# Will this change to a Trainium2 kernel pass its check?

The kernel runs 3 model parts in a row (wan, longf, mobilellm) on the 8 cores of one Trainium2 chip. It is written with Tile and Bass and kept as a source tree under src/, which a build step joins into one file. The check builds it, runs it in the instruction-level simulator with the race detector on, and compares the outputs with a reference. The source before the change passes.

## The change

~~~diff
--- a/src/common/lines.py
+++ b/src/common/lines.py
@@ -29,6 +29,8 @@
             engine.dma_start(out=dst, in_=src).then_inc(sem, 16)
             entry[1] += 16
         entry[2] += [tensor, *reads]
+    def arrived(self, line, group):
+        line.engine.wait_ge(*self.groups[group][:2])
     def weights(self, name, line=None):
         stream = self.kit.stream
         slot = stream.slot(name)
--- a/src/schedule.py
+++ b/src/schedule.py
@@ -14,22 +14,17 @@
 from src.wan import weights as w_weights
 from src.wan.tokens import own, rows_of
 FIRST, LAST = w_plan.STAGES[0], m_plan.STAGES[-1]
-GROUPS_OF_LOADS = ("load_a", "load_c0", "load_x0", "load_x1", "load_b", "load_c", "load_d", "load_e", "load_f", "load_g", "load_h", "load_i", "load_j", "load_k", "load_l")
+GROUPS_OF_LOADS = ("load_a", "load_c0", "load_x0", "load_x1", "load_x2", "load_b", "load_c", "load_d", "load_e", "load_f", "load_g", "load_h", "load_i", "load_j", "load_k", "load_l")
 def begin(kit):
     sync, act = (kit.nc.sync, kit.pid_sp), (kit.nc.scalar, kit.pid_act)
     with section(kit, "loads") as s:
+        norm.load(kit, s, 0, act, sync)
         mod.load_cond(kit, s, kit.nc.sync)
         s.prefetch(1, kit.nc.scalar)
         s.prefetch(1, kit.nc.sync)
-        norm.load(kit, s, 0, act, sync)
-        norm.load(kit, s, 1, sync)
-        mod.load_vectors(kit, s, kit.nc.sync)
-        consts.load_halves(kit, s, kit.nc.sync)
-        w_bias.load(kit, s)
-        w_bias.load_gains(kit, s)
+        norm.load(kit, s, 1, act, sync)
 def late_loads(kit):
     with section(kit, "late loads") as s:
-        w_bias.load_late(kit, s, kit.nc.sync)
         s.load("load_e", kit.sb["x_own"], own(kit.sb["x_own"], kit.ins["wan_x"], kit.pid_sp))
         w_bias.load_gain(kit, s)
 def wan_layer(kit, y0):
@@ -40,6 +35,8 @@
     qkv.keys(kit)
     qkv.queries(kit)
     qkv.values(kit)
+    with section(kit, "wan bias") as s:
+        w_bias.load_late(kit, s, kit.nc.sync)
     w_attention.run(kit)
     late_loads(kit)
     mod.gates(kit)
--- a/src/wan/mod.py
+++ b/src/wan/mod.py
@@ -47,15 +47,13 @@
     s.dve.did(nc.vector.tensor_scalar(out=sb["vecs"][:, 12:24], in0=sb["vecs"][:, 12:24], scalar1=1.0, scalar2=None, op0=ALU.add))
     s.finish(s.dve, sb["vecs"], kit.ps[3])
     s.finish(s.pe, sb["vec_rows"], sb["ident"])
-def first(kit, s, between):
+def first(kit, s):
     sb, (pe, act) = kit.sb, (s.pe, s.act)
     cols, rows = kit.bank(5)[:, 0:12], kit.bank(4)[0:12, 0:128]
     pe.after(act, 1)
     partial(kit, s, ["w_mod_a0", "w_mod_a1"], 2, range(12), cols)
     pe.after(act, empty_cols(kit, act, sb["mod_a"][:], cols, (pe, pe.n)))
-    turned = turn_cols(kit, s, sb["mod_a"][:], rows)
-    between()
-    n = empty_rows(kit, act, sb["mod_a_row"][:], rows, (pe, turned))
+    n = empty_rows(kit, act, sb["mod_a_row"][:], rows, (pe, turn_cols(kit, s, sb["mod_a"][:], rows)))
     s.finish(act, sb["mod_a"], sb["mod_a_row"], kit.ps[2])
     s.finish(pe, sb["cond"], sb["ident_f"])
     return n
--- a/src/wan/norm.py
+++ b/src/wan/norm.py
@@ -3,12 +3,13 @@
 from src.common.lines import section
 from src.common.norms import moments, normalize, rsqrt, stats
 from src.common.warm import warm
-from src.wan import config as C, mod
+from src.wan import bias, config as C, mod
 from src.wan.tokens import half
-def load(kit, s, piece, *queues):
-    x = kit.sb[f"x_half{piece}"]
-    for i, (engine, pid) in enumerate(queues):
-        s.load(f"load_x{piece}", x, half(x, kit.ins["wan_x"], pid % 2, 2 * piece, 2)[i::len(queues)], engine)
+def load(kit, s, i, *queues, count=1):
+    x = kit.sb[f"x_half{i // 2}"]
+    for j, (engine, pid) in enumerate(queues):
+        parts = half(x[:, i % 2:i % 2 + count, :], kit.ins["wan_x"], pid % 2, i, count)
+        s.load(f"load_x{i}", x, parts[j::len(queues)], engine)
 def load_rope(kit, s, engine, pid):
     for name in ("cos", "sin"):
         s.load("load_d", kit.sb[name], half(kit.sb[name], kit.ins[f"wan_{name}"], pid % 2, 0, 4), engine)
@@ -36,43 +37,46 @@
             x = Measure(kit, s)
             mod.condition(kit, s)
             nc.scalar.preload_act_table_set(EXP_SET)
-            warm(kit, s, 2, 4)
-            x.root(0, x.look(0))
-            seen = x.look(1)
-            rows = mod.first(kit, s, lambda: x.root(1, seen))
+            rows = mod.first(kit, s)
+            s.sp.after(s.act, rows)
+            load(kit, s, 2, (nc.sync, kit.pid_sp), (nc.scalar, kit.pid_act), count=2)
+            mod.load_vectors(kit, s, nc.sync)
+            consts.load_halves(kit, s, nc.sync)
+            bias.load(kit, s)
+            s.prefetch(2)
             for i in range(2):
+                x.root(i, x.look(i))
                 x.divide(i)
+            s.arrived(s.pe, "load_a")
             mod.vectors(kit, s)
-            s.sp.after(s.act, rows)
-            s.prefetch(2)
+            bias.load_gains(kit, s)
             load_rope(kit, s, nc.sync, kit.pid_sp)
             s.load("load_b", sb["mem"], [(sb["mem"][:], kit.ins["wan_mem"][:, :])])
             consts.load_pick(kit, s, nc.sync, kit.pid_sp)
             s.finish(s.dve, sb["ln_stat0"], sb["x_half0"])
             s.finish(s.act, sb["ln_stat0"], sb["eps6"])
-            s.finish(s.pe, sb["heat"], kit.ps[1])
 class Turned:
     def __init__(self, kit, s):
         self.kit, self.s, self.turned, self.emptied, self.free = kit, s, {}, {}, {}
     def begin(self):
         kit, s = self.kit, self.s
         warm(kit, s, 0, 4)
-        for k in range(C.KT):
-            self.turn(0, k)
-        warm(kit, s, 0, 8)
+        for a in range(2):
+            for k in range(C.KT):
+                self.turn(0, k, (a,))
         ready = mod.apply_first(kit, s, kit.bank(1)[:, 0:24])
-        s.refill(s.act, ready, "w_o0")
+        s.refill(s.act, ready, "w_o4")
         return ready
     def bank(self, b, k):
         return 4 + k % 4 if b else 2 + k // 2
     def psum(self, b, k):
         at = 0 if b else 256 * (k % 2)
         return self.kit.bank16(self.bank(b, k))[:, at:at + 256]
-    def turn(self, b, k):
+    def turn(self, b, k, tiles=range(2)):
         kit, pe = self.kit, self.s.pe
         if self.bank(b, k) in self.free:
             pe.after(*self.free[self.bank(b, k)])
-        for a in range(2):
+        for a in tiles:
             last = kit.nc.tensor.transpose(self.psum(b, k)[:, a * 128:(a + 1) * 128], tile(kit, 2 * b + a)[:, k * 128:(k + 1) * 128], kit.sb["ident"][:])
         self.turned[b, k] = pe.did(last)
     def modulate(self, b, k, line):
--- a/src/wan/qkv.py
+++ b/src/wan/qkv.py
@@ -7,7 +7,7 @@
 KEYS, QUERIES = 0, 1
 BY_ACT = 6
 FIRST = (0, 1, 6, 7, 2, 8, 9, 3, 10, 11, 4, 5)
-AHEAD = 8
+AHEAD = 3
 def project(kit, s, name, i, psum, order=range(C.KT), step=lambda j: None):
     w = [s.weights(f"w_{name}{j}") for j in range(2)] if i == 0 else [kit.stream.get(f"w_{name}{j}") for j in range(2)]
     if name != "v":
@@ -61,26 +61,26 @@
             pe, act, dve = s.pe, s.act, s.dve
             tables = norm.rope_tables(kit, s)
             s.claim(s.pool, sb["sum_k_row"])
-            for seen, i in [(x.look(i), i) for i in (2, 3)]:
-                x.root(i, seen)
+            ready, seen = tiles.begin(), x.look(2)
+            act.after(act, ready)
+            for k in range(BY_ACT):
+                tiles.modulate(0, k, act)
+            x.root(2, seen)
+            dve.after(act, ready)
+            for k in range(BY_ACT, C.KT):
+                tiles.modulate(0, k, dve)
+            x.root(3, x.look(3))
             for i in (2, 3):
                 x.divide(i)
             divided = dve.n
-            ready = tiles.begin()
-            act.after(act, ready)
-            for k in range(BY_ACT):
-                tiles.modulate(0, k, act)
-            dve.after(act, ready)
-            for k in range(BY_ACT, C.KT):
-                tiles.modulate(0, k, dve)
             def other(j):
                 if j == 0:
                     pe.after(dve, divided)
                 tiles.turn(1, j)
                 tiles.modulate(1, j, act if j % 5 in (0, 2) else dve)
             def second(j):
-                if j < AHEAD:
-                    other(j)
+                for i in range(AHEAD if j == C.KT - 1 else 0):
+                    other(i)
             def third(j):
                 if j + AHEAD < C.KT:
                     other(j + AHEAD)
@@ -163,7 +163,7 @@
                     pe.after(act, free[1])
                 act.after(pe, project(kit, s, "v", i, p))
                 if i == 1:
-                    s.refill(pe, upto="w_o4")
+                    s.refill(pe, upto="w_cq1")
                 free[i] = act.did(nc.scalar.activation(sb["v_own"][:, i, :], p, ACT.Copy))
                 s.touch(act, 4 + i % 2)
             s.finish(act, sb["v_own"])
~~~

## Review

The diff adds arrived to src/common/lines.py, which waits on the first two entries of a load group. In that file, how does load assign a semaphore and a count to a group, and what do after, finish and the section's end do?

~~~text
$ cat -n src/common/lines.py | sed -n '1,80p'
1	from contextlib import contextmanager
2	class Line:
3	    def __init__(self, engine, sem):
4	        self.engine, self.sem, self.n = engine, sem, 0
5	    def did(self, inst, by=1):
6	        inst.then_inc(self.sem, by)
7	        self.n += by
8	        return self.n
9	    def after(self, line, n=None):
10	        self.engine.wait_ge(line.sem, line.n if n is None else n)
11	class Section:
12	    def __init__(self, kit):
13	        nc, sem = kit.nc, kit.sems
14	        self.kit, self.done, self.loaded, self.read, self.groups, self.touched, self.recent = kit, {}, {}, {}, {}, {}, []
15	        self.pe, self.dve, self.act = Line(nc.tensor, sem["pe"]), Line(nc.vector, sem["dve"]), Line(nc.scalar, sem["act"])
16	        self.pool, self.sp = Line(nc.gpsimd, sem["pool"]), Line(nc.sync, sem["sp"])
17	    def finish(self, line, *tensors, n=None):
18	        self.done.setdefault((line.sem, line.n if n is None else n), []).extend(t[:] for t in tensors)
19	    def claim(self, line, *tensors):
20	        line.engine.clobber_nop([line.engine.lower_ap(t[:]) for t in tensors])
21	    def touch(self, line, *banks):
22	        for bank in banks:
23	            self.touched[line.sem, bank // 2] = line.n
24	    def load(self, group, tensor, parts, engine=None, reads=()):
25	        engine = engine or self.kit.nc.sync
26	        sem = self.kit.sems[group]
27	        entry = self.groups.setdefault(group, [sem, 0, []])
28	        for dst, src in parts:
29	            engine.dma_start(out=dst, in_=src).then_inc(sem, 16)
30	            entry[1] += 16
31	        entry[2] += [tensor, *reads]
32	    def weights(self, name, line=None):
33	        stream = self.kit.stream
34	        slot = stream.slot(name)
35	        if slot in self.loaded:
36	            (line or self.pe).engine.wait_ge(stream.sems[slot], self.loaded[slot])
37	        return stream.get(name)
38	    def drop(self, name, line=None, n=None, hold=False):
39	        stream, line = self.kit.stream, line or self.pe
40	        self.read[stream.slot(name)] = (line, line.n if n is None else n)
41	        stream.release(name)
42	        if not hold:
43	            self.refill()
44	    def release(self, name):
45	        self.kit.stream.release(name)
46	    def refill(self, line=None, n=None, upto=None, pace=None):
47	        stream = self.kit.stream
48	        if line:
49	            self.sp.after(line, n)
50	        while (slot := stream.free(upto)) is not None:
51	            if slot in self.read:
52	                self.sp.after(*self.read[slot])
53	            if pace and len(self.recent) >= pace:
54	                self.sp.engine.wait_ge(*self.recent[-pace])
55	            self.loaded[slot] = stream.issue(self.loaded.get(slot, 0))
56	            self.recent.append((stream.sems[slot], self.loaded[slot]))
57	    def prefetch(self, count, engine=None):
58	        stream = self.kit.stream
59	        for _ in range(count):
60	            slot = stream.free(None)
61	            self.loaded[slot] = stream.issue(engine=engine)
62	    def keep(self, *names, line=None):
63	        stream, line = self.kit.stream, line or self.pe
64	        for name in names:
65	            self.read[stream.slot(name)] = (line, line.n)
66	    def close(self):
67	        stream = self.kit.stream
68	        for slot, (line, n) in self.read.items():
69	            if slot not in self.loaded:
70	                self.finish(line, stream.slots[slot], n=n)
71	        for (sem, pair), n in self.touched.items():
72	            self.done.setdefault((sem, n), []).append(self.kit.ps[pair][:])
73	        for line in (self.pe, self.dve, self.act, self.pool, self.sp):
74	            if line.n:
75	                self.done.setdefault((line.sem, line.n), [])
76	        for sem, n, tensors in self.groups.values():
77	            self.done.setdefault((sem, n), []).extend(t[:] for t in tensors)
78	        for slot, n in self.loaded.items():
79	            self.done.setdefault((stream.sems[slot], n), []).append(stream.slots[slot][:])
80	@contextmanager
~~~

load adds one increment of 16 per part to the group's semaphore and keeps the running total, and close hands each group's tensors over at that total (lines 24-31, 76-77). Lines 81 on were not shown. What does a section do at its end?

~~~text
$ cat -n src/common/lines.py | sed -n '80,150p'
80	@contextmanager
81	def section(kit, name):
82	    s = Section(kit)
83	    with kit.tc.tile_critical(name=name, done=s.done):
84	        yield s
85	        s.close()
~~~

The diff reworks load, Turned and the section in the function measure in src/wan/norm.py. Which waits guard look, root and divide there, and where was sb["heat"] or bank pair kit.ps[1] used?

~~~text
$ cat -n src/wan/norm.py | sed -n '1,80p'
1	from src.common import consts
2	from src.common.base import ACT, ALU, EXP_SET
3	from src.common.lines import section
4	from src.common.norms import moments, normalize, rsqrt, stats
5	from src.common.warm import warm
6	from src.wan import config as C, mod
7	from src.wan.tokens import half
8	def load(kit, s, piece, *queues):
9	    x = kit.sb[f"x_half{piece}"]
10	    for i, (engine, pid) in enumerate(queues):
11	        s.load(f"load_x{piece}", x, half(x, kit.ins["wan_x"], pid % 2, 2 * piece, 2)[i::len(queues)], engine)
12	def load_rope(kit, s, engine, pid):
13	    for name in ("cos", "sin"):
14	        s.load("load_d", kit.sb[name], half(kit.sb[name], kit.ins[f"wan_{name}"], pid % 2, 0, 4), engine)
15	def tile(kit, i):
16	    return kit.sb[f"x_half{i // 2}"][:, i % 2, :]
17	class Measure:
18	    def __init__(self, kit, s):
19	        self.kit, self.s, self.roots = kit, s, {}
20	        self.st = [kit.sb[f"ln_stat{i // 2}"][:, 21 * (i % 2):21 * (i % 2) + 21] for i in range(C.TILES)]
21	    def look(self, i):
22	        for c in range(3):
23	            stats(self.s, tile(self.kit, i), self.st[i], c, 3)
24	        self.seen = moments(self.s, self.st[i], 3)
25	        return self.seen
26	    def root(self, i, seen):
27	        self.s.act.after(self.s.dve, seen)
28	        self.roots[i] = rsqrt(self.s, self.st[i][:, 20:21], self.st[i][:, 19:20], "eps6")
29	    def divide(self, i):
30	        self.s.dve.after(self.s.act, self.roots[i])
31	        normalize(self.s, tile(self.kit, i), tile(self.kit, i), self.st[i][:, 18:19], self.st[i][:, 20:21])
32	def measure(kit):
33	    nc, sb = kit.nc, kit.sb
34	    with mod.spread_first(kit):
35	        with section(kit, "wan modulation a, norm") as s:
36	            x = Measure(kit, s)
37	            mod.condition(kit, s)
38	            nc.scalar.preload_act_table_set(EXP_SET)
39	            warm(kit, s, 2, 4)
40	            x.root(0, x.look(0))
41	            seen = x.look(1)
42	            rows = mod.first(kit, s, lambda: x.root(1, seen))
43	            for i in range(2):
44	                x.divide(i)
45	            mod.vectors(kit, s)
46	            s.sp.after(s.act, rows)
47	            s.prefetch(2)
48	            load_rope(kit, s, nc.sync, kit.pid_sp)
49	            s.load("load_b", sb["mem"], [(sb["mem"][:], kit.ins["wan_mem"][:, :])])
50	            consts.load_pick(kit, s, nc.sync, kit.pid_sp)
51	            s.finish(s.dve, sb["ln_stat0"], sb["x_half0"])
52	            s.finish(s.act, sb["ln_stat0"], sb["eps6"])
53	            s.finish(s.pe, sb["heat"], kit.ps[1])
54	class Turned:
55	    def __init__(self, kit, s):
56	        self.kit, self.s, self.turned, self.emptied, self.free = kit, s, {}, {}, {}
57	    def begin(self):
58	        kit, s = self.kit, self.s
59	        warm(kit, s, 0, 4)
60	        for k in range(C.KT):
61	            self.turn(0, k)
62	        warm(kit, s, 0, 8)
63	        ready = mod.apply_first(kit, s, kit.bank(1)[:, 0:24])
64	        s.refill(s.act, ready, "w_o0")
65	        return ready
66	    def bank(self, b, k):
67	        return 4 + k % 4 if b else 2 + k // 2
68	    def psum(self, b, k):
69	        at = 0 if b else 256 * (k % 2)
70	        return self.kit.bank16(self.bank(b, k))[:, at:at + 256]
71	    def turn(self, b, k):
72	        kit, pe = self.kit, self.s.pe
73	        if self.bank(b, k) in self.free:
74	            pe.after(*self.free[self.bank(b, k)])
75	        for a in range(2):
76	            last = kit.nc.tensor.transpose(self.psum(b, k)[:, a * 128:(a + 1) * 128], tile(kit, 2 * b + a)[:, k * 128:(k + 1) * 128], kit.sb["ident"][:])
77	        self.turned[b, k] = pe.did(last)
78	    def modulate(self, b, k, line):
79	        nc, sb, p = self.kit.nc, self.kit.sb, self.psum(b, k)
80	        scale, shift, out = sb["mod"][:, 12 + k:13 + k], sb["mod"][:, k:k + 1], sb[f"h_t{b}"][:, k, :]
~~~

The diff drops the between argument of first in src/wan/mod.py and moves load_vectors into the norm section. Which tiles and groups do condition, load_vectors, vectors and first use, and what does each wait for?

~~~text
$ cat -n src/wan/mod.py | sed -n '1,75p'
1	from src.common.base import ACT, ALU, BF
2	from src.common.exchange import gather
3	from src.common.lines import section
4	from src.wan import config as C
5	def load_cond(kit, s, engine):
6	    s.load("load_l", kit.sb["cond_row"], [(kit.sb["cond_row"][:], kit.ins["wan_cond"][:, :])], engine)
7	def load_vectors(kit, s, engine):
8	    sb, ins = kit.sb, kit.ins
9	    rows, blocks = sb["vec_rows"], lambda x: x.rearrange("(a b) -> a b", b=128)
10	    s.load("load_a", rows, [
11	        (rows[0:72, :], blocks(ins["wan_b_mod"][:])), (rows[72:89, :], blocks(ins["wan_b_up"][0:2176])),
12	        (rows[89:90, :], blocks(ins["wan_b_up"][2112:2240])), (rows[90:93, :], blocks(ins["wan_b_v"][:])),
13	    ], engine)
14	def partial(kit, s, names, per, blocks, psum, last_of_all=True):
15	    views = [s.weights(n) for n in names]
16	    for b in blocks:
17	        for k in range(3):
18	            w = views[k // per][:, k % per, b * 128:b * 128 + 128]
19	            last = kit.nc.tensor.matmul(psum[:, b:b + 1], lhsT=w, rhs=kit.sb["cond"][:, k:k + 1], start=k == 0, stop=k == 2)
20	    s.pe.did(last)
21	    for n in names if last_of_all else ():
22	        s.drop(n, hold=True)
23	def empty_cols(kit, line, cols, psum, n):
24	    line.after(*n)
25	    return line.did(line.engine.tensor_copy(cols, psum) if line.engine is kit.nc.vector else line.engine.activation(cols, psum, ACT.Copy))
26	def turn_cols(kit, s, cols, psum):
27	    for i in range(cols.shape[1] // 12):
28	        last = kit.nc.tensor.transpose(psum[:, 128 * i:128 * i + 128], cols[:, 12 * i:12 * i + 12], kit.sb["ident_f"][:])
29	    return s.pe.did(last)
30	def empty_rows(kit, line, rows, psum, n):
31	    return empty_cols(kit, line, rows, psum.rearrange("p (a f) -> p a f", a=rows.shape[1]), n)
32	def add_up(kit, s, rows, psum):
33	    return s.pe.did(kit.nc.tensor.matmul(psum, lhsT=rows, rhs=kit.sb["halves"][:], start=True, stop=True))
34	def condition(kit, s):
35	    nc, sb, (pe, act), cond = kit.nc, kit.sb, (s.pe, s.act), kit.bank(7)[:, 0:3]
36	    for k in range(3):
37	        last = nc.tensor.matmul(cond[:, k:k + 1], lhsT=sb["cond_row"][0:1, k * 128:k * 128 + 128], rhs=sb["ones_sq"][0:1, 0:1], start=True, stop=True)
38	    act.after(pe, pe.did(last))
39	    act.did(nc.scalar.activation(sb["cond"][:], cond, ACT.Silu))
40	    s.finish(act, kit.ps[3])
41	    s.finish(pe, sb["cond_row"], sb["ones_sq"])
42	def vectors(kit, s):
43	    nc, sb, vecs = kit.nc, kit.sb, kit.bank16(6)[:, 0:93]
44	    s.dve.after(s.pe, s.pe.did(nc.tensor.transpose(vecs, sb["vec_rows"][:, :], sb["ident"][0:93, 0:93])))
45	    s.dve.did(nc.vector.tensor_copy(sb["vecs"][:], vecs))
46	    s.dve.after(s.dve)
47	    s.dve.did(nc.vector.tensor_scalar(out=sb["vecs"][:, 12:24], in0=sb["vecs"][:, 12:24], scalar1=1.0, scalar2=None, op0=ALU.add))
48	    s.finish(s.dve, sb["vecs"], kit.ps[3])
49	    s.finish(s.pe, sb["vec_rows"], sb["ident"])
50	def first(kit, s, between):
51	    sb, (pe, act) = kit.sb, (s.pe, s.act)
52	    cols, rows = kit.bank(5)[:, 0:12], kit.bank(4)[0:12, 0:128]
53	    pe.after(act, 1)
54	    partial(kit, s, ["w_mod_a0", "w_mod_a1"], 2, range(12), cols)
55	    pe.after(act, empty_cols(kit, act, sb["mod_a"][:], cols, (pe, pe.n)))
56	    turned = turn_cols(kit, s, sb["mod_a"][:], rows)
57	    between()
58	    n = empty_rows(kit, act, sb["mod_a_row"][:], rows, (pe, turned))
59	    s.finish(act, sb["mod_a"], sb["mod_a_row"], kit.ps[2])
60	    s.finish(pe, sb["cond"], sb["ident_f"])
61	    return n
62	def rows(kit, name):
63	    flat = lambda x: x[:].rearrange("p a f -> p (a f)")
64	    return flat(kit.sb[f"{name}_rows"]), flat(kit.sb[f"{name}_row"])
65	def spread_first(kit):
66	    return gather(kit, [rows(kit, "mod_a")], "R p f -> S (R p) f")
67	def apply_first(kit, s, psum):
68	    nc, sb = kit.nc, kit.sb
69	    nc.tensor.matmul(psum, lhsT=sb["mod_a_rows"][:, 0, :], rhs=sb["halves"][:], start=True, stop=False)
70	    s.act.after(s.pe, s.pe.did(nc.tensor.matmul(psum, lhsT=sb["ident_f"][:], rhs=sb["vecs"][:, 0:24], start=False, stop=True)))
71	    s.finish(s.pe, sb["vecs"])
72	    return s.act.did(nc.scalar.activation(sb["mod"][:, 0:24], psum, ACT.Copy))
73	class Second:
74	    def __init__(self, kit, s):
75	        self.kit, self.s, self.freed = kit, s, {}
~~~

Those lines showed condition in bank 7, vectors in bank 6, first in banks 5 and 4, and vectors reading vec_rows of group load_a on PE without a wait of its own (mod.py 42-49). The new wait takes the total of load_a, and load_late moves section. Hazards: a count of load_a that load_gains could meet, group semaphores shared by two sections, x_half1 loaded where it may share memory, dropped warm-up banks, turn order. Which lines use each load group?

~~~text
$ grep -rnE '"load_[a-z][0-9]?"|GROUPS_OF_LOADS|def load|x_half|def half' src
src/wan/tokens.py:3:def half(dst, src, t, first, count):
src/wan/norm.py:8:def load(kit, s, piece, *queues):
src/wan/norm.py:9:    x = kit.sb[f"x_half{piece}"]
src/wan/norm.py:12:def load_rope(kit, s, engine, pid):
src/wan/norm.py:14:        s.load("load_d", kit.sb[name], half(kit.sb[name], kit.ins[f"wan_{name}"], pid % 2, 0, 4), engine)
src/wan/norm.py:16:    return kit.sb[f"x_half{i // 2}"][:, i % 2, :]
src/wan/norm.py:49:            s.load("load_b", sb["mem"], [(sb["mem"][:], kit.ins["wan_mem"][:, :])])
src/wan/norm.py:51:            s.finish(s.dve, sb["ln_stat0"], sb["x_half0"])
src/wan/norm.py:92:        s.finish(s.pe, sb["x_half0"], sb["x_half1"], sb["ident"], sb["ident_f"], sb["halves"], sb["mod_a_rows"], sb["heat"])
src/wan/norm.py:93:        s.finish(s.dve, sb["mod"], sb["h_t0"], sb["h_t1"], sb["x_half1"], sb["ln_stat1"])
src/wan/bias.py:3:def load(kit, s):
src/wan/bias.py:5:    s.load("load_k", sb["brow_g"], [(sb["brow_g"][row:row + 1, col:col + 384], ins[f"wan_{name}"][:].unsqueeze(0)) for name, (row, col) in GROUPED.items()])
src/wan/bias.py:6:def load_gains(kit, s):
src/wan/bias.py:8:        s.load("load_c", kit.sb[name], [(kit.sb[name][:], kit.ins[f"wan_{src}"][:].partition_broadcast(128))])
src/wan/bias.py:9:def load_late(kit, s, engine):
src/wan/bias.py:11:    s.load("load_e", sb["brow"], [(sb["brow"][32 * i:32 * i + 1, :], ins[f"wan_{name}"][:].unsqueeze(0)) for i, name in enumerate(WIDE)], engine)
src/wan/bias.py:12:def load_gain(kit, s):
src/wan/bias.py:14:        s.load("load_i", kit.sb[name], [(kit.sb[name][:], kit.ins[f"wan_{src}"][:].partition_broadcast(128))])
src/wan/bias.py:15:def load_down(kit, s):
src/wan/bias.py:16:    s.load("load_f", kit.sb["b_down"], [(kit.sb["b_down"][:], kit.ins["wan_b_down"][:].partition_broadcast(128))])
src/wan/plan.py:17:    ("x_half0", [128, 2, D], BF, "w_mod", "w_qkv"), ("x_half1", [128, 2, D], BF, "w_mod", "w_q"), *((f"ln_stat{j}", [128, 42], F32, "w_mod", "w_q") for j in range(2)), *((f"h_t{b}", [128, KT, 256], BF, "w_q", "w_qkv") for b in range(2)),
src/wan/mod.py:5:def load_cond(kit, s, engine):
src/wan/mod.py:6:    s.load("load_l", kit.sb["cond_row"], [(kit.sb["cond_row"][:], kit.ins["wan_cond"][:, :])], engine)
src/wan/mod.py:7:def load_vectors(kit, s, engine):
src/wan/mod.py:10:    s.load("load_a", rows, [
src/wan/up.py:19:        def half(m, t):
src/wan/weights.py:4:def loads(kit):
src/wan/memkv.py:5:    return kit.sb["x_half0"][:, 0, :].rearrange("p (k f) -> p k f", f=128)
src/wan/memkv.py:28:    s.finish(s.act, sb["x_half0"])
src/wan/qkv.py:130:            s.finish(pe, sb["x_half0"], sb["sum_k_rows"], sb["pick_k"], kit.ps[3])
src/wan/qkv.py:186:            s.finish(pe, sb["h_t0"], sb["h_t1"], sb["ones_sq"], sb["brow_g"], sb["x_half0"], sb["rot"], sb["sum_rows"], sb["pick"], sb["ident"], sb["mk"], sb["diag_k"], sb["diag_q"], sb["diag_m"], *kit.ps)
src/mobilellm/enter.py:6:def load(kit, s, engine):
src/mobilellm/enter.py:8:        s.load("load_h", kit.sb[f"m_{name}"], [(kit.sb[f"m_{name}"][:], kit.ins[f"mobilellm_{name}"][:, :].rearrange("(i p) d -> p i d", p=128))], engine)
src/mobilellm/enter.py:26:            s.load("load_j", sb["m_yo"], parts, reads=[sb["m_yt"]])
src/mobilellm/enter.py:27:def load_weights(kit):
src/mobilellm/enter.py:29:        s.load("load_g", kit.sb["m_w"], list(projections(kit, kit.sb["m_w"])))
src/mobilellm/weights.py:11:def loads(kit):
src/schedule.py:17:GROUPS_OF_LOADS = ("load_a", "load_c0", "load_x0", "load_x1", "load_b", "load_c", "load_d", "load_e", "load_f", "load_g", "load_h", "load_i", "load_j", "load_k", "load_l")
src/schedule.py:33:        s.load("load_e", kit.sb["x_own"], own(kit.sb["x_own"], kit.ins["wan_x"], kit.pid_sp))
src/schedule.py:92:        kit.sems = {name: tc.alloc_semaphore(name) for name in ("pe", "dve", "act", "pool", "sp", *GROUPS_OF_LOADS)}
(50 lines in all)
~~~

The load groups are shown only in part by the list above, which was cut short of its 50 lines. Section bodies are handed to tc.tile_critical with a done dictionary (src/common/lines.py line 83). Which library lines define tile_critical?

~~~text
$ grep -rnE 'tile_critical|done\b.*(dict|sem)|clobber_nop|sem_clear|clear_sem' lib/concourse
(library or docs, not printed)
~~~

load_e is used for brow in load_late (bias.py line 11) and for x_own (schedule.py line 33); the change puts these in two sections. The list was cut, so load_a elsewhere is still open. The library search gave tile_critical at lib/concourse/tile_rust.pyi line 849. What does it promise on reused done semaphores?

~~~text
$ cat -n lib/concourse/tile_rust.pyi | sed -n '847,926p'
(library or docs, not printed)
~~~

Next come the cut list of load groups and the names load_halves, load_pick, warm, heat and vec_rows in the diff. Which lines load on which groups, and where is vec_rows placed?

~~~text
$ grep -rnE 'load_a|load_halves|load_pick|"load_c0"|"heat"|"vec_rows|"ident"|s\.load\(|vec_rows|"brow|"cond_row|def (half|own|warm|slot|issue|free)\b' src
src/wan/down.py:45:        self.added[c] = self.s.pe.did(self.kit.nc.tensor.matmul(self.banks[c], lhsT=self.kit.sb["ident"][:], rhs=other, start=False, stop=True))
src/wan/down.py:62:        self.s.finish(self.s.pe, sb["hid"], sb["ident"], sb[f"part{self.half}_oth"])
src/wan/tokens.py:3:def half(dst, src, t, first, count):
src/wan/tokens.py:11:def own(dst, src, pid):
src/wan/norm.py:11:        s.load(f"load_x{piece}", x, half(x, kit.ins["wan_x"], pid % 2, 2 * piece, 2)[i::len(queues)], engine)
src/wan/norm.py:14:        s.load("load_d", kit.sb[name], half(kit.sb[name], kit.ins[f"wan_{name}"], pid % 2, 0, 4), engine)
src/wan/norm.py:38:            nc.scalar.preload_act_table_set(EXP_SET)
src/wan/norm.py:49:            s.load("load_b", sb["mem"], [(sb["mem"][:], kit.ins["wan_mem"][:, :])])
src/wan/norm.py:50:            consts.load_pick(kit, s, nc.sync, kit.pid_sp)
src/wan/norm.py:53:            s.finish(s.pe, sb["heat"], kit.ps[1])
src/wan/norm.py:76:            last = kit.nc.tensor.transpose(self.psum(b, k)[:, a * 128:(a + 1) * 128], tile(kit, 2 * b + a)[:, k * 128:(k + 1) * 128], kit.sb["ident"][:])
src/wan/norm.py:92:        s.finish(s.pe, sb["x_half0"], sb["x_half1"], sb["ident"], sb["ident_f"], sb["halves"], sb["mod_a_rows"], sb["heat"])
src/wan/bias.py:5:    s.load("load_k", sb["brow_g"], [(sb["brow_g"][row:row + 1, col:col + 384], ins[f"wan_{name}"][:].unsqueeze(0)) for name, (row, col) in GROUPED.items()])
src/wan/bias.py:8:        s.load("load_c", kit.sb[name], [(kit.sb[name][:], kit.ins[f"wan_{src}"][:].partition_broadcast(128))])
src/wan/bias.py:11:    s.load("load_e", sb["brow"], [(sb["brow"][32 * i:32 * i + 1, :], ins[f"wan_{name}"][:].unsqueeze(0)) for i, name in enumerate(WIDE)], engine)
src/wan/bias.py:14:        s.load("load_i", kit.sb[name], [(kit.sb[name][:], kit.ins[f"wan_{src}"][:].partition_broadcast(128))])
src/wan/bias.py:16:    s.load("load_f", kit.sb["b_down"], [(kit.sb["b_down"][:], kit.ins["wan_b_down"][:].partition_broadcast(128))])
src/wan/bias.py:20:        rhs = kit.sb["brow_g"][row:row + 1, col + lo:col + lo + n]
src/wan/bias.py:23:        rhs = kit.sb["brow"][row:row + 1, lo:lo + n]
src/wan/query.py:56:    s.finish(pe, *(sb[f"x1_t{c}"] for c in range(3)), sb["brow"], sb["ones_sq"], sb["q2"])
src/wan/cross.py:47:            n = dve.did(dve.engine.tensor_scalar(out=sb["diag4"][:, j, :], in0=sb["ident"][:], scalar1=inverse[:, j:j + 1], scalar2=None, op0=ALU.mult))
src/wan/cross.py:118:        s.finish(s.pe, sb["memkv_all"], sb["p2"], sb["p2_t"], sb["heat"], *(sb[f"q2_t{c}"] for c in range(3)), *(sb[f"cmix{c}"] for c in range(3)), *kit.ps)
src/wan/cross.py:119:        s.finish(s.dve, sb["p2_t"], sb["ident"], *(sb[f"q2_t{c}"] for c in range(3)))
src/wan/cross_output.py:52:                line.after(pe, pe.did(nc.tensor.transpose(p, sb["x2_h"][:, k * 128:(k + 1) * 128], sb["ident"][:])))
src/wan/cross_output.py:63:            s.finish(pe, *(sb[f"cmix{c}"] for c in range(3)), sb["x2_h"], sb["ident"], sb["heat"], *kit.ps)
src/wan/plan.py:5:    ("cond_row", [1, 384], BF, "w_mod", "w_ln"), ("cond", [128, 3], BF, "w_mod", "w_attn"),
src/wan/plan.py:6:    ("vec_rows", [93, 128], BF, "w_mod", "w_ln"), ("vecs", [128, 93], F32, "w_mod", "w_up"),
src/wan/plan.py:14:    ("brow", [128, D], BF, "w_attn", "w_cq"), ("brow_g", [128, 768], BF, "w_mod", "w_qkv"),
src/wan/mod.py:6:    s.load("load_l", kit.sb["cond_row"], [(kit.sb["cond_row"][:], kit.ins["wan_cond"][:, :])], engine)
src/wan/mod.py:9:    rows, blocks = sb["vec_rows"], lambda x: x.rearrange("(a b) -> a b", b=128)
src/wan/mod.py:10:    s.load("load_a", rows, [
src/wan/mod.py:37:        last = nc.tensor.matmul(cond[:, k:k + 1], lhsT=sb["cond_row"][0:1, k * 128:k * 128 + 128], rhs=sb["ones_sq"][0:1, 0:1], start=True, stop=True)
src/wan/mod.py:41:    s.finish(pe, sb["cond_row"], sb["ones_sq"])
src/wan/mod.py:44:    s.dve.after(s.pe, s.pe.did(nc.tensor.transpose(vecs, sb["vec_rows"][:, :], sb["ident"][0:93, 0:93])))
src/wan/mod.py:49:    s.finish(s.pe, sb["vec_rows"], sb["ident"])
src/wan/wide.py:32:        last = kit.nc.tensor.transpose(psum[:, j * 128:(j + 1) * 128], src[:, (k + j) * 128:(k + j + 1) * 128], kit.sb["ident"][:])
src/wan/up.py:19:        def half(m, t):
src/wan/memkv.py:20:            last = nc.tensor.transpose(kit.bank16(4 + q)[:, j * 128:(j + 1) * 128], sb["mem"][:, k * 128:(k + 1) * 128], sb["ident"][:])
src/wan/memkv.py:27:    s.finish(s.pe, sb["mem"], sb["ident"])
src/wan/qkv.py:46:    s.finish(s.pe, sb["h_t0"], sb["h_t1"], sb["ones_sq"], sb["brow_g"])
(83 lines in all)
~~~

The list showed x_half0 and x_half1 placed by src/wan/plan.py line 17, x_half0 with the stages w_mod to w_qkv and x_half1 with w_mod to w_q. Which other tiles share the first stage, and what lifetimes do vec_rows, brow and x_own have?

~~~text
$ cat -n src/wan/plan.py | sed -n '1,60p'
1	from src.common.base import BF, F32
2	from src.wan.config import D, G, H, HALF, HEADS, HT, KT, TILES
3	STAGES = ["w_mod", "w_ln", "w_q", "w_qkv", "w_attn", "w_mix", "w_o", "w_cq", "w_cross", "w_co", "w_up", "w_down", "w_out"]
4	BUFFERS = [
5	    ("cond_row", [1, 384], BF, "w_mod", "w_ln"), ("cond", [128, 3], BF, "w_mod", "w_attn"),
6	    ("vec_rows", [93, 128], BF, "w_mod", "w_ln"), ("vecs", [128, 93], F32, "w_mod", "w_up"),
7	    ("mod_a", [128, 12], F32, "w_mod", "w_ln"), ("mod_a_row", [12, 1, 128], F32, "w_mod", "w_q"), ("mod_a_rows", [96, 1, 128], F32, "w_mod", "w_q"),
8	    ("mod_b", [128, 24], F32, "w_attn", "w_attn"), ("mod_b_row", [12, 2, 128], F32, "w_attn", "w_mix"), ("mod_b_rows", [96, 2, 128], F32, "w_attn", "w_o"),
9	    ("gate_rows", [12, 2, 128], BF, "w_o", "w_cross"),
10	    ("mod", [128, 72], F32, "w_mod", "w_co"),
11	    ("mem", [128, D], BF, "w_mod", "w_q"), 
12	    ("mk", [128, G], BF, "w_qkv", "w_qkv"), ("memkv", [128, 6, 128], BF, "w_qkv", "w_o"),
13	    ("memkv_all", [128, 8, 6, 128], BF, "w_qkv", "w_cross"),
14	    ("brow", [128, D], BF, "w_attn", "w_cq"), ("brow_g", [128, 768], BF, "w_mod", "w_qkv"),
15	    ("g_q", [128, G], BF, "w_mod", "w_qkv"), ("g_k", [128, G], BF, "w_mod", "w_qkv"), ("g_ck", [128, G], BF, "w_mod", "w_qkv"),
16	    ("g_cq", [128, D], BF, "w_attn", "w_cq"),
17	    ("x_half0", [128, 2, D], BF, "w_mod", "w_qkv"), ("x_half1", [128, 2, D], BF, "w_mod", "w_q"), *((f"ln_stat{j}", [128, 42], F32, "w_mod", "w_q") for j in range(2)), *((f"h_t{b}", [128, KT, 256], BF, "w_q", "w_qkv") for b in range(2)),
18	    ("cos", [128, TILES, 64], BF, "w_mod", "w_q"), ("sin", [128, TILES, 64], BF, "w_mod", "w_q"),
19	    ("cos2", [128, TILES, 64, 2], BF, "w_q", "w_qkv"), ("sin2", [128, TILES, 64, 2], BF, "w_q", "w_qkv"),
20	    ("raw", [128, 2, G], BF, "w_q", "w_qkv"), ("rope_a", [128, 2, G], BF, "w_q", "w_qkv"), ("rope_b", [128, 2, G], BF, "w_q", "w_qkv"),
21	    ("rot", [128, 2, TILES, G], BF, "w_q", "w_qkv"), ("square", [128, 512], BF, "w_q", "w_cq"),
22	    ("ssq", [128, 9], F32, "w_q", "w_qkv"), ("sum_k_row", [4, 128], F32, "w_q", "w_qkv"), ("sum_k_rows", [32, 128], F32, "w_q", "w_qkv"), ("sum_row", [5, 128], F32, "w_qkv", "w_qkv"), ("sum_rows", [40, 128], F32, "w_qkv", "w_qkv"),
23	    ("rstd", [128, 9], F32, "w_qkv", "w_qkv"), ("stat", [128, 64], F32, "w_o", "w_co"),
24	    ("diag_k", [128, 4, 128], BF, "w_qkv", "w_qkv"), ("diag_q", [128, 4, 128], BF, "w_qkv", "w_qkv"), ("diag4", [128, 4, 128], BF, "w_o", "w_cross"), ("diag_m", [128, 128], BF, "w_qkv", "w_qkv"),
25	    *((f"k_{o}{h}", [128, 512], BF, "w_qkv", "w_attn") for h in range(HEADS) for o in ("own", "oth")),
26	    ("v_own", [128, TILES, G], BF, "w_qkv", "w_attn"), ("v_oth", [128, TILES, G], BF, "w_qkv", "w_attn"),
27	    *((f"q_t{h}", [128, 512], BF, "w_qkv", "w_attn") for h in range(HEADS)),
28	    ("prob_wide", [128, 3, 1024], BF, "w_attn", "w_attn"), ("prob_t_wide", [128, 3, 1024], BF, "w_attn", "w_attn"),
29	    ("diag", [128, 3, 2, 128], BF, "w_attn", "m_attn"), ("att_stat", [128, 24], F32, "w_attn", "m_attn"),
30	    *((f"mix{h}", [128, 8, 64], BF, "w_attn", "w_mix") for h in range(3)), *((f"mix_all{h}", [128, 8, 64], BF, "w_attn", "w_o") for h in range(3)),
31	    ("x_own", [128, D], BF, "w_attn", "w_o"), ("gate2", [128, D], BF, "w_attn", "w_o"), ("gate5", [128, D], BF, "w_attn", "l_o"),
32	    ("x1", [128, D], F32, "w_o", "w_up"), ("b_co", [128, D], BF, "w_attn", "w_o"), ("b_down", [128, D], BF, "w_up", "w_up"), ("x1_b", [128, D], BF, "w_o", "w_o"), *((f"x1_t{c}", [128, 4, 128], BF, "w_o", "w_cq") for c in range(3)),
33	    ("q2", [128, D], BF, "w_o", "w_cq"), *((f"q2_t{c}", [128, 4, 128], BF, "w_o", "w_cross") for c in range(3)), ("cq", [128, 4], F32, "w_o", "w_cross"),
34	    ("p2", [128, H, 256], BF, "w_o", "w_cross"), ("p2_t", [128, 2 * H, 128], BF, "w_o", "w_cross"),
35	    *((f"cmix{c}", [128, 4, 128], BF, "w_o", "w_co") for c in range(3)), ("x2", [128, D], F32, "w_co", "l_o"),
36	    ("x2_h", [128, D], BF, "w_co", "w_co"), *((f"h2{o}{c}", [128, 4, 128], BF, "w_co", "w_up") for c in range(3) for o in ("", "_oth")),
37	    ("hid", [128, HT, 256], BF, "w_up", "l_o"), ("x2g", [128, 384], F32, "w_down", "l_o"),
38	    *((f"part{i}{o}", [128, HALF], BF, "w_down", "l_o") for i in range(2) for o in ("", "_oth")),
39	    *((f"y0_{h}", [128, HALF], BF, "w_down", "l_down") for h in ("lo", "hi")),
40	]
~~~

The stub at line 849 did not answer how done semaphores are reused. The group list shows load_gains on load_c, and plan.py line 14 places brow from w_attn. Open: load_e in the two sections wan bias and late loads, load_pick's group, the bank and AHEAD order. What do the pages in docs say of done= and of using one semaphore in two sections?

~~~text
$ grep -rnE 'done ?=|`done`|tile_critical.*(sem|clear|zero|wait)|(clear|reset|zero).*(critical|section)|(critical|section).*(clear|reset|zero)' docs
(library or docs, not printed)
~~~

The page 02-tile.md, line 147, allows one semaphore in the done= of several sections, because each section reckons its listed values from its own start; that answers for load_e in principle. From the diff's hunks in qkv.py one open hazard is the smaller AHEAD and the later transposes. Which banks do the key projections use, in what order do first, second and third run, and what do their steps wait for?

~~~text
$ cat -n src/wan/qkv.py | sed -n '11,90p'
11	def project(kit, s, name, i, psum, order=range(C.KT), step=lambda j: None):
12	    w = [s.weights(f"w_{name}{j}") for j in range(2)] if i == 0 else [kit.stream.get(f"w_{name}{j}") for j in range(2)]
13	    if name != "v":
14	        bias_row(kit, psum, f"b_{name}")
15	    for j, k in enumerate(order):
16	        step(j)
17	        h = kit.sb[f"h_t{i // 2}"][:, k, i % 2 * 128:i % 2 * 128 + 128]
18	        last = kit.nc.tensor.matmul(psum, lhsT=h, rhs=w[k // 6][:, k % 6, :], start=name == "v" and j == 0, stop=j == C.KT - 1)
19	    n = s.pe.did(last)
20	    if i == C.TILES - 1:
21	        s.drop(f"w_{name}0", hold=True)
22	        s.drop(f"w_{name}1", hold=True)
23	    return n
24	def rotate(kit, s, which, i, psum, gain, n=None):
25	    nc, sb, dve, act = kit.nc, kit.sb, s.dve, s.act
26	    at = 4 * which + i
27	    act.after(s.pe, n)
28	    act.after(act)
29	    act.did(nc.scalar.activation(sb["square"][:, 0:C.G], psum, ACT.Square, accum_out=sb["ssq"][:, at:at + 1]))
30	    dve.after(act)
31	    raw = sb["raw"][:, i % 2, :]
32	    dve.did(nc.vector.tensor_tensor(out=raw, in0=psum, in1=sb[gain][:], op=ALU.mult))
33	    s.touch(dve, i)
34	    pairs = lambda x: x.rearrange("p (h f a) -> p h f a", h=3, a=2)
35	    cos = sb["cos2"][:, i, :, :].unsqueeze(1).to_broadcast([128, 3, 64, 2])
36	    dve.after(dve)
37	    a, b = sb["rope_a"][:, i % 2, :], sb["rope_b"][:, i % 2, :]
38	    dve.did(nc.vector.tensor_tensor(out=pairs(a), in0=pairs(raw), in1=cos, op=ALU.mult))
39	    for x in range(2):
40	        sin = sb["sin2"][:, i, :, x].unsqueeze(1).to_broadcast([128, 3, 64])
41	        dve.did(nc.vector.tensor_tensor(out=pairs(b)[:, :, :, x], in0=pairs(raw)[:, :, :, 1 - x], in1=sin, op=ALU.mult))
42	    dve.after(dve)
43	    dve.did(nc.vector.tensor_tensor(out=sb["rot"][:, which, i, :], in0=a, in1=b, op=ALU.add))
44	def rotated_all(kit, s, gain):
45	    sb = kit.sb
46	    s.finish(s.pe, sb["h_t0"], sb["h_t1"], sb["ones_sq"], sb["brow_g"])
47	    s.finish(s.act, sb["square"], sb["ssq"])
48	    s.finish(s.dve, sb["raw"], sb["rope_a"], sb["rope_b"], sb["rot"], sb[gain], sb["cos2"], sb["sin2"])
49	def sums_out(kit, s, first, row, psum):
50	    nc, sb, n = kit.nc, kit.sb, row.shape[0]
51	    s.pe.after(s.act)
52	    s.act.after(s.pe, s.pe.did(nc.tensor.transpose(psum[0:n, 0:128], sb["ssq"][:, first:first + n], sb["ident_f"][:])))
53	    s.act.did(nc.scalar.activation(row[:], psum[0:n, 0:128], ACT.Copy))
54	    s.finish(s.act, row)
55	    s.finish(s.pe, sb["ssq"], sb["ident_f"])
56	def keys(kit):
57	    sb = kit.sb
58	    with gather(kit, [(sb["sum_k_rows"][:], sb["sum_k_row"][:])], "R p f -> S (R p) f"):
59	        with section(kit, "wan keys") as s:
60	            tiles, x, at = norm.Turned(kit, s), norm.Measure(kit, s), [kit.bank(i)[:, 0:C.G] for i in range(C.TILES)]
61	            pe, act, dve = s.pe, s.act, s.dve
62	            tables = norm.rope_tables(kit, s)
63	            s.claim(s.pool, sb["sum_k_row"])
64	            for seen, i in [(x.look(i), i) for i in (2, 3)]:
65	                x.root(i, seen)
66	            for i in (2, 3):
67	                x.divide(i)
68	            divided = dve.n
69	            ready = tiles.begin()
70	            act.after(act, ready)
71	            for k in range(BY_ACT):
72	                tiles.modulate(0, k, act)
73	            dve.after(act, ready)
74	            for k in range(BY_ACT, C.KT):
75	                tiles.modulate(0, k, dve)
76	            def other(j):
77	                if j == 0:
78	                    pe.after(dve, divided)
79	                tiles.turn(1, j)
80	                tiles.modulate(1, j, act if j % 5 in (0, 2) else dve)
81	            def second(j):
82	                if j < AHEAD:
83	                    other(j)
84	            def third(j):
85	                if j + AHEAD < C.KT:
86	                    other(j + AHEAD)
87	                tiles.need(1, j)
88	            ends = [
89	                project(kit, s, "k", 0, at[0], FIRST, lambda j: tiles.need(0, FIRST[j])),
90	                project(kit, s, "k", 1, at[1], step=second), project(kit, s, "k", 2, at[2], step=third),
~~~

load_halves, load_pick and the refill and prefetch calls in the diff lead to src/common. What do the stream's free and issue and the warm-up matmuls read and write?

~~~text
$ grep -rnE 'load\(|load_|"group|def (free|issue|release|slot|get|warm|load.*)\(|upto|free|wait_ge|then_inc|heat|return' src/common
src/common/warm.py:1:def warm(kit, s, bank, count):
src/common/warm.py:3:        kit.nc.tensor.matmul(kit.bank(bank), lhsT=kit.sb["ident"][:], rhs=kit.sb["heat"][:], start=True, stop=True)
src/common/base.py:16:    return n
src/common/base.py:22:        return self.ps[b // 2][:, (b % 2) * 512:(b % 2) * 512 + 512]
src/common/base.py:24:        return self.ps[p][:, :]
src/common/base.py:26:        return self.bank(b).bitcast(BF)
src/common/base.py:28:    return (pid + 6 - HEADS_FROM) % 6
src/common/base.py:30:    return bass.ds(start, size)
src/common/arena.py:7:    return (n + PAD - 1) // PAD * PAD
src/common/arena.py:12:            return out
src/common/arena.py:34:            return f"{name}: no {size} bytes at {first}..{last}"
src/common/arena.py:37:    return out
src/common/arena.py:58:        return self.of[name]
src/common/lines.py:6:        inst.then_inc(self.sem, by)
src/common/lines.py:8:        return self.n
src/common/lines.py:10:        self.engine.wait_ge(line.sem, line.n if n is None else n)
src/common/lines.py:24:    def load(self, group, tensor, parts, engine=None, reads=()):
src/common/lines.py:29:            engine.dma_start(out=dst, in_=src).then_inc(sem, 16)
src/common/lines.py:36:            (line or self.pe).engine.wait_ge(stream.sems[slot], self.loaded[slot])
src/common/lines.py:37:        return stream.get(name)
src/common/lines.py:44:    def release(self, name):
src/common/lines.py:46:    def refill(self, line=None, n=None, upto=None, pace=None):
src/common/lines.py:50:        while (slot := stream.free(upto)) is not None:
src/common/lines.py:54:                self.sp.engine.wait_ge(*self.recent[-pace])
src/common/lines.py:60:            slot = stream.free(None)
src/common/stream.py:15:        return [(dst, src)]
src/common/stream.py:18:    return [(dst[(*at, slice(i * size, (i + 1) * size))], src[(*at, slice(i * size, (i + 1) * size))]) for i in range(parts)]
src/common/stream.py:20:    return Load(name, shape, lambda view: [(view, src)], piece)
src/common/stream.py:35:        return flat.rearrange(f"p ({dims}) -> p {dims}", **{f"d{j}": d for j, d in enumerate(load.shape)})
src/common/stream.py:36:    def issue(self, count=0, engine=None):
src/common/stream.py:40:            (engine or self.nc.sync).dma_start(out=dst, in_=src).then_inc(self.sems[i % RING_SLOTS], 16)
src/common/stream.py:43:        return count
src/common/stream.py:44:    def slot(self, name):
src/common/stream.py:45:        return self.at[name] % RING_SLOTS
src/common/stream.py:46:    def free(self, upto):
src/common/stream.py:47:        ready = self.issued < min(self.at[upto] if upto else len(self.loads), self.released + RING_SLOTS)
src/common/stream.py:48:        return self.issued % RING_SLOTS if ready else None
src/common/stream.py:49:    def release(self, name):
src/common/stream.py:52:    def get(self, name):
src/common/stream.py:55:        return self.view(i)
(75 lines in all)
~~~

The qkv.py lines gave the order: second steps, then third steps, with need(1, j) before each use of h_t1. The common grep showed stream.free and warm.py line 3, but was cut before it could show the group of load_halves or load_pick, so that group stays open. Do the moved loads and the new wait order everything?

## Verdict

1. vec_rows now loads inside the section where PE transposes it (mod.py 42-44). Earlier close (lines.py 76-77) handed it over. Now arrived waits on PE for load_a; load_vectors adds 4 parts x 16 = 64 (mod.py 7-13, lines.py 28-30), issued ahead of that wait. load_gains uses load_c and bias.load load_k (bias.py 5, 8), so neither can meet it. Open: the group of load_pick and load_halves was not printed.
2. The SP wait on rows follows from condition and first, which need no late load (mod.py 34-61). No cycle shows.
3. x_half1 arrives under load_x2; close hands it to the keys section. x_half0 is listed under load_x0 and load_x1.
4. Dropping warm and its finish from measure leaves PSUM banks 7, 6, 5, 4 there (mod.py 35, 43, 52).
5. load_e now serves brow and x_own in two sections; 02-tile.md 147 lets sections share a semaphore. Open: whether brow is allocated before w_attention.run.
6. AHEAD 3: third issues other(j + 3) before need(1, j); banks 4 + k % 4 (norm.py 67) give a ring of four, guarded by free (norm.py 73). Lines setting free were not read. DVE and ACT meet in look, root, divide order, without a cycle.
7. Refill limits: free stays within released + RING_SLOTS (stream.py 47). Open: the later slots' readers.
Heaviest risk is step 1; the wait likely holds.

Forecast: passes.

## The check

~~~text
tile_stack_wan_longf_mobilellm.py: 49 modules, 2703 lines
Relative error of output 0 in the simulator: 2.555e-03
Relative error of output 1 in the simulator: 5.175e-03
Relative error of output 2 in the simulator: 6.220e-03
1 passed
~~~

## What the pass rests on

The check confirmed a pass with output errors of 2.555e-03, 5.175e-03 and 6.220e-03, so the moved loads and the new wait sufficed; it did not show which of them matter. The group of load_halves and load_pick was not shown and is not needed here. When the arrived line alone is taken away from measure, what does the check report for vec_rows?

The line s.arrived(s.pe, "load_a") makes PE wait for the DMAs that load_vectors starts on the SP queue in the same section. Between the instructions of a section's own body Tile puts no waits (02-tile.md line 118), and close hands vec_rows over to later users, so this is the wait in the lines read that puts the transpose in mod.vectors behind the DMA writes. SP issues them after ACT's copy of mod_a_row, which itself follows PE's turn_cols. Without the wait PE goes straight on from turn_cols to the transpose and should read vec_rows before any byte has arrived: a bad read of uninitialized SBUF.

~~~diff
--- a/src/wan/norm.py
+++ b/src/wan/norm.py
@@ -47,7 +47,6 @@
             for i in range(2):
                 x.root(i, x.look(i))
                 x.divide(i)
-            s.arrived(s.pe, "load_a")
             mod.vectors(kit, s)
             bias.load_gains(kit, s)
             load_rope(kit, s, nc.sync, kit.pid_sp)
~~~

The build should succeed and the simulator should stop with a bad read: PE's transpose in src/wan/mod.py vectors likely reads uninitialized bytes of vec_rows. A race report on vec_rows between PE and the DMA is the less likely form.

~~~text
tile_stack_wan_longf_mobilellm.py: 49 modules, 2702 lines
E   concourse.bass_interp.WorkerRaceCondition: Worker process crashed during simulation: 1 (exit code 1), 2 (exit code 1), 3 (exit code 1), 4 (exit code 1), 5 (exit code 1), 6 (exit code 1), 7 (exit code 1), 8 (exit code 1)
E   Worker 1 raised bass_rust.RaceCondition: Single-core race (core 0)
E   WRITE(timed_kernel/vec_rows_290) without proper synchronization with prior op READ(timed_kernel/vec_rows_290) which is PE instruction #41, but this WRITE is only synchronized with PE instructions through #40. The current op is SDMA packets on HWDGE queue of SP (qSPDynamicHW) engines 0,1,2,3,4,5,6,7,8,9,10,11 (#11 on engine 0).
E   Prior Instruction I-455 :  PE Matmult out=[dt.bfloat16@ps3_set:[[2048, 128], [1, 93]]] in=[dt.bfloat16@timed_kernel/ident_142_set:[[128, 93], [1, 93]], dt.bfloat16@timed_kernel/vec_rows_290_set:[[128, 93], [1, 128]]] start_tensor_calc=True stop_tensor_calc=True is_transpose=True tile_size=(128, 128) tile_position=(0, 0)  update:S[pe]++1 layer=timed_kernel
E   Current Instruction I-421 :  SP DMACopy out=[dt.bfloat16@timed_kernel/vec_rows_290_set:[[128, 72], [1, 128]]] in=[dt.bfloat16@wan_b_mod_set:[[128, 72], [1, 128]]] queue=qSPDynamicHW mode=Copy oob_is_err=True cce_op=AluOpType.bypass single_packet=False ant_dge_precooked=True  update:S[load_a]+=16 layer=timed_kernel
E   Prior READ AP: PhysicalAccessPattern(ap=[[128, 93], [1, 128]], offset=0, dtype=dt.bfloat16, dynamic_ap_info=None, memref='timed_kernel/vec_rows_290', memsetref='timed_kernel/vec_rows_290_set', shape_register=None, bass_ap=None)
E   Current WRITE AP: PhysicalAccessPattern(ap=[[128, 72], [1, 128]], offset=0, dtype=dt.bfloat16, dynamic_ap_info=None, memref='timed_kernel/vec_rows_290', memsetref='timed_kernel/vec_rows_290_set', shape_register=None, bass_ap=None)
E   Shadow view of prior READ:98
E   Shadow view of current WRITE:115
E   Prior Instruction Traceback:
E     File "test_sim_stack_wan_longf_mobilellm.py", line 1161, in test_tile_stack_wan_longf_mobilellm
E       _rtest()
E     File "test_sim_stack_wan_longf_mobilellm.py", line 867, in test_tile_stack_wan_longf_mobilellm
E       _ret = tile_stack_wan_longf_mobilellm_kernel(tc, ins, outs)
E     File "src/main.py:7, in tile_stack_wan_longf_mobilellm_kernel
E       schedule__run(tc, ins, outs)
E     File "src/schedule.py:94, in schedule__run
E       schedule__wan_layer(kit, y0)
E     File "src/schedule.py:34, in schedule__wan_layer
E       wan_norm__measure(kit)
E     File "src/wan/norm.py:50, in wan_norm__measure
E       wan_mod__vectors(kit, s)
E     File "src/wan/mod.py:44, in wan_mod__vectors
E       s.dve.after(s.pe, s.pe.did(nc.tensor.transpose(vecs, sb["vec_rows"][:, :], sb["ident"][0:93, 0:93])))
E   Current Instruction Traceback:
E     File "test_sim_stack_wan_longf_mobilellm.py", line 1161, in test_tile_stack_wan_longf_mobilellm
E       _rtest()
E     File "test_sim_stack_wan_longf_mobilellm.py", line 867, in test_tile_stack_wan_longf_mobilellm
E       _ret = tile_stack_wan_longf_mobilellm_kernel(tc, ins, outs)
E     File "src/main.py:7, in tile_stack_wan_longf_mobilellm_kernel
E       schedule__run(tc, ins, outs)
E     File "src/schedule.py:94, in schedule__run
E       schedule__wan_layer(kit, y0)
E     File "src/schedule.py:34, in schedule__wan_layer
E       wan_norm__measure(kit)
E     File "src/wan/norm.py:43, in wan_norm__measure
E       wan_mod__load_vectors(kit, s, nc.sync)
E     File "src/wan/mod.py:10, in wan_mod__load_vectors
E       s.load("load_a", rows, [
E     File "src/common/lines.py:29, in load
E       engine.dma_start(out=dst, in_=src).then_inc(sem, 16)
E   caused by RuntimeError: in instruction I-421: OpDebugInfo(OpDebugInfoData { op_name: None, tensorizer_id: None, filename: Some("tile_stack_wan_longf_mobilellm.py"), lineno: Some(220), bass_funcname: Some("common_lines__Section.load"), kernel_name: Some("test_tile_stack_wan_longf_mobilellm:timed_kernel"), 
E   (The other workers' errors are in this exception's `raised`, and on stderr.)
1 failed
~~~

## Why

In src/wan/norm.py, s.arrived(s.pe, "load_a") makes PE wait on semaphore load_a, to which load_vectors' four DMAs on the SP queue add 64, before mod.vectors transposes vec_rows. The changed kernel passed; with that line alone removed, the run stopped with RaceCondition: the SP DMA's write to vec_rows was synchronized with PE only through instruction #40, and the transpose that reads vec_rows is #41. The runs do not isolate the load_e split, the x_half1 load or AHEAD = 3.

The forecast slipped at the form of the failure: it expected a read of uninitialized bytes, but a race between that read and the DMA's write was reported.

In these runs the transpose of vec_rows held with the load in an earlier section, or in its own section behind PE's wait on load_a, and raced there without that wait.

Read before the verdict: src/common/lines.py:1-80, src/common/lines.py:80-150, src/wan/norm.py:1-80, src/wan/mod.py:1-75, lib/concourse/tile_rust.pyi:847-926, src/wan/plan.py:1-60, src/wan/qkv.py:11-90.
